# Will this change to a Trainium2 kernel pass its check?

The kernel runs 4 model parts in a row (falcon, t5enc, olmo, t5dec) on the 8 cores of one Trainium2 chip. It is written with Tile and Bass and kept as a source tree under src/, which a build step joins into one file. The check builds it, runs it in the instruction-level simulator with the race detector on, and compares the outputs with a reference. The source before the change passes.

## The change

~~~diff
--- a/src/falcon/down.py
+++ b/src/falcon/down.py
@@ -5,62 +5,48 @@
 from src.common.planner import Later, act_us, dve_us, mm_us
 from src.common.routes import ALL_ENGINES, NEAR_ENGINES, lanes_to_rank0, to_distance
 from src.falcon.config import DC, KF, NS
-def _down_order(s):
-    if s < NS - 1:
-        return [(i, 0, DC) for i in (1, 2, 3, 0)]
-    others = lambda lo, n: [(i, lo, n) for i in (1, 2, 3)]
-    own = [(0, lo, P) for lo in range(0, DC, P)]
-    return [*others(0, 256), own[0], *others(256, 128), *others(384, 128), *own[1:]]
 def plan_down(k, s):
-    rest = k.tile(f"rest{s}", [P, DC], F32, key="rest", plus=s * 2 * KB)
+    rest = k.rest[s] = k.tile(f"rest{s}", [P, DC], F32, key="rest", plus=s * 2 * KB)
     sum_base = lambda: k.nc.vector.tensor_tensor(rest[:], k.x2[s][:], k.b_down[:], ALU.add)
-    base = k.op(f"down{s}.base", {"dve": (0.6, k.scoped(f"down{s}", sum_base))}, [k.hid_ready[s][0]], 50 + s)
-    got, done = {c: base for c in range(0, DC, P)}, []
-    for n, (i, lo, width) in enumerate(_down_order(s)):
-        bank, cut, columns = ("acc", "s0", "acc", "s1")[n % 4], slice(lo, lo + width), range(lo, lo + width, P)
-        if s == NS - 1 and not i:
-            bank = "pv" if lo < 2 * P else "acc"
-        so_far = {got[c] for c in columns}
-        if i:
-            got.update(dict.fromkeys(columns, _plan_other(k, s, i, cut, bank, rest, so_far)))
-        else:
-            done.append((lo, width, _plan_own(k, s, cut, bank, rest, so_far)))
-    return done
-def _matmuls(k, s, i, cut, acc, f0, count):
-    pairs = ((k.hid[s][:, f, :], k.w_down[i][f // 4][:, f % 4, cut]) for f in range(f0, f0 + count))
-    return accumulate(k.nc, acc.opened()[:, : cut.stop - cut.start], pairs, start=f0 == 0, stop=f0 + count == KF)
-def _plan_own(k, s, cut, bank, rest, so_far):
-    name, width = f"down{s}.0.{cut.start}", cut.stop - cut.start
+    got = k.op(f"down{s}.base", {"dve": (0.6, k.scoped(f"down{s}", sum_base))}, [k.hid_ready[s][0]], 50 + s)
+    for i, bank in ((1, "acc"), (2, "s0"), (3, "acc")):
+        k.summed, k.sent = _plan_other(k, s, i, bank)
+        if s < NS - 1:
+            add = k.scoped(f"down{s}", lambda i=i: _add(k, s, i, rest[:]))
+            got = k.op(f"down{s}.{i}.add", {"dve": (dve_us(DC), add)}, [k.sent, got], 50 + s)
+    return _plan_own(k, s, got)
+def _add(k, s, i, out):
+    return k.nc.vector.tensor_tensor(out, k.rest[s][:], k.recv[s][:, i - 1, :], ALU.add)
+def _matmuls(k, s, i, acc, f0, count):
+    pairs = ((k.hid[s][:, f, :], k.w_down[i][f // 4][:, f % 4, :]) for f in range(f0, f0 + count))
+    return accumulate(k.nc, acc.opened()[:], pairs, start=f0 == 0, stop=f0 + count == KF)
+def _plan_own(k, s, got):
+    tag, bank = f"down{s}", "s1"
     acc = Later(lambda: k.tagged(bank, (P, DC), name="down"))
     steps = []
     for f0 in range(0, KF, 4):
         needs = [k.hid_ready[s][f0 // 4], k.ready_down[0][f0 // 4]]
-        steps.append((f0, mm_us(width, 4), lambda f0=f0: _matmuls(k, s, 0, cut, acc, f0, 4), needs))
-    first, prev = k.chain(name, f"down{s}", bank, steps, 50 + s)
-    final = lambda: k.nc.vector.tensor_tensor(k.final[s][:, cut], acc[:, :width], rest[:, cut], ALU.add)
-    cost = 0.1 + dve_us(width)
-    return k.op(f"{name}.final", {"dve": (cost, k.scoped(f"down{s}", final))}, [prev, *so_far], 5, closes=[first])
-def _plan_other(k, s, i, cut, bank, rest, so_far):
-    tag, lo, width = f"down{s}", cut.start, cut.stop - cut.start
+        steps.append((f0, mm_us(DC, 4), lambda f0=f0: _matmuls(k, s, 0, acc, f0, 4), needs))
+    first, prev = k.chain(f"{tag}.0", tag, bank, steps, 50 + s)
+    out = (k.final[s] if s < NS - 1 else k.rest[s])[:]
+    final = lambda: k.nc.vector.tensor_tensor(out, acc[:], k.rest[s][:], ALU.add)
+    return k.op(f"{tag}.final", {"dve": (0.1 + dve_us(DC), k.scoped(tag, final))}, [prev, got], 5, closes=[first])
+def _plan_other(k, s, i, bank):
+    tag = f"down{s}"
     acc = Later(lambda: k.tagged(bank, (P, DC), name="down"))
-    part = k.tile(f"part{s}_{i}_{lo}", [P, width], key="part", plus=((3 * s + i - 1) * DC + lo) * 2)
+    part = k.tile(f"part{s}_{i}", [P, DC], key="part", plus=(3 * s + i - 1) * DC * 2)
     def section():
         acc.open()
         done = {("act", 1): [part, acc[:]], ("pe", 1): [k.hid[s], *k.w_down[i]]}
         with k.relay.section(f"{tag}_{i}", done) as relay:
-            relay.step("pe", _matmuls(k, s, i, cut, acc, 0, KF))
+            relay.step("pe", _matmuls(k, s, i, acc, 0, KF))
             relay.wait(k.nc.scalar, "pe", 1)
-            relay.step("act", k.nc.scalar.copy(part[:], acc[:, :width]))
+            relay.step("act", k.nc.scalar.copy(part[:], acc[:]))
     deps = [*k.hid_ready[s], *k.ready_down[i]]
-    pe = k.op(f"{tag}.{i}.{lo}", {"pe": (mm_us(width, KF), k.scoped(tag, section))}, deps, 50 + s, opens=bank)
-    copied = k.op(f"{tag}.{i}.{lo}.copy", {"act": (act_us(width), lambda: None)}, [pe], 9, closes=[pe])
-    k.summed, k.sent = pe, _to_distance(k, s, i, cut, part, copied)
-    add = lambda: k.nc.vector.tensor_tensor(rest[:, cut], rest[:, cut], k.recv[s][:, i - 1, cut], ALU.add)
-    return k.op(f"{tag}.{i}.{lo}.add", {"dve": (dve_us(width), k.scoped(tag, add))}, [k.sent, *so_far], 50 + s)
-def _to_distance(k, s, i, cut, part, copied):
-    name, engines = f"part{s}_{i}_{cut.start}", ALL_ENGINES if i == 1 else NEAR_ENGINES
-    dst = k.recv[s][:, i - 1, cut]
-    return k.exchange(name, to_distance(name, engines, i, part[:], dst), "down", [dst], [copied], 8, 3.0)
+    pe = k.op(f"{tag}.{i}", {"pe": (mm_us(DC, KF), k.scoped(tag, section))}, deps, 50 + s, opens=bank)
+    copied = k.op(f"{tag}.{i}.copy", {"act": (act_us(DC), lambda: None)}, [pe], 9, closes=[pe])
+    name, engines, dst = f"part{s}_{i}", ALL_ENGINES if i == 1 else NEAR_ENGINES, k.recv[s][:, i - 1, :]
+    return pe, k.exchange(name, to_distance(name, engines, i, part[:], dst), "down", [dst], [copied], 8, 3.0)
 def plan_rows_to_all(k, s, ready, summed, sent):
     nc, tag = k.nc, f"rows{s}"
     turned = Later(lambda: k.tagged("st", (P, DC // P, P), BF16, name="rows_t"))
@@ -84,28 +70,29 @@
     q = k.op(f"{tag}.squares", {"act": (act_us(DC), k.scoped(tag, squares))}, [ready], 8)
     o = k.op(f"{tag}.out", {"dve": (0.7, k.scoped(tag, out))}, [t, q], 5, closes=[t])
     a = k.send(tag, send, [o, sent], 5, 12.0)
-    places = {0: k.final[s][:].unsqueeze(1), **{r: t[:] for r, t in k.natural[s].items()}}
-    _to_rank0(k, s, slice(0, DC), [ready, a], places)
-def _to_rank0(k, s, cut, deps, places):
-    name, width = f"natural{s}.{cut.start}", cut.stop - cut.start
-    runs = sorted(places)
-    def place(rank):
-        first = max(r for r in runs if r <= rank)
-        return places[first][:, rank - first, cut]
-    def send():
-        sets, piece = {name: range(1, 8)}, (k.final[s][:, cut], place)
-        to_rank0(k.ex, sets, [piece], own=False, lanes=lanes_to_rank0(small=width <= P), group="rows")
+    b = k.send(f"gather{s}", lambda: _send_rows(k, s), [ready, a], 5, 4.0)
+    k.op(f"store{s}", {"sp": (0.5, k.scoped(f"store{s}", lambda: _store_rows(k, s)))}, [b], 60)
+def _place(k, s, rank):
+    first = max(r for r in k.natural[s] if r <= rank)
+    return k.natural[s][first][:, rank - first, :]
+def _send_rows(k, s):
+    pieces = [(k.final[s][:], lambda rank: _place(k, s, rank))]
+    to_rank0(k.ex, {f"natural{s}": range(1, 8)}, pieces, own=False, lanes=lanes_to_rank0(small=False), group="rows")
+def _store_rows(k, s):
     pairs = []
-    for first in runs:
-        end = first + places[first].shape[1]
+    for first, places in {**k.natural[s], 0: k.final[s][:].unsqueeze(1)}.items():
+        end = first + places.shape[1]
         for lo, hi in ((first, min(end, 4)), (max(first, 4), end)):
             if lo < hi:
                 rows = slice((2 * s + lo // 4) * P, (2 * s + lo // 4 + 1) * P)
                 dst = k.prog.outs[0][rows, :].rearrange("p (c n) -> p c n", n=DC)
-                pairs.append((dst[:, lo % 4 : lo % 4 + hi - lo, cut], places[first][:, lo - first : hi - first, cut]))
-    arrived = k.send(f"gather{s}.{cut.start}", send, deps, 5, 4.0)
-    emit = k.scoped(f"store{s}", lambda: store_rows(k.tc, pairs))
-    k.op(f"store{s}.{cut.start}", {"sp": (0.5, emit)}, [arrived], 60)
-def plan_last_rows(k, s, lo, width, ready):
-    _to_rank0(k, s, slice(lo, lo + width), [ready], {0: k.rows[:]})
+                pairs.append((dst[:, lo % 4 : lo % 4 + hi - lo, :], places[:, lo - first : hi - first, :]))
+    store_rows(k.tc, pairs)
+def last_rows(k):
+    s = NS - 1
+    for i in (1, 2, 3):
+        _add(k, s, i, (k.final[s] if i == 3 else k.rest[s])[:])
+    _send_rows(k, s)
+    _store_rows(k, s)
+    k.ex.settle_all()
 
--- a/src/falcon/plan.py
+++ b/src/falcon/plan.py
@@ -11,7 +11,7 @@
     x=92, xn=100, h=108, w_qkv=124, v=148, ka=153, qa=161, pt=169, mix=181, junk=182,
     w_up2=92, w_up3=108,
     w_down1=124, w_down2=140, recv=156, part=168, rest=181,
-    nat0=81, nat1=116, nat2=76, nat2_6=123, nat2_7=180,
+    nat0=81, nat1=116, nat2=76, nat2_6=123, nat2_7=180, nat3=56, final3=63,
 )
 BANKS = dict(acc=(0, 1), s0=(2,), s1=(3,), st=(4,), pv=(6, 7))
 def plan():
--- a/src/falcon/stages.py
+++ b/src/falcon/stages.py
@@ -3,7 +3,7 @@
 from src.common.planner import Planned
 from src.falcon.attention import plan_attention, plan_exchange_mix
 from src.falcon.config import DC, NB, NS
-from src.falcon.down import plan_down, plan_last_rows, plan_rows_to_all
+from src.falcon.down import plan_down, plan_rows_to_all
 from src.falcon.mlp import plan_load_w_down, plan_load_w_up, plan_up
 from src.falcon.oproj import plan_ln2, plan_loads_o, plan_o_proj
 from src.falcon.plan import BANKS, plan
@@ -48,32 +48,29 @@
     k.planner.run()
     k.ex.settle_all()
 def down_and_rows(k, guest, landing_sums):
-    k.rows = k.tile("rows3", [P, 8, DC], key="rows", plus=3 * 8 * KB)
     k.final = [k.tile(f"final{s}", [P, DC], key="mix_src", plus=s * KB) for s in range(NS - 1)]
-    k.final.append(k.rows[:, 0, :])
+    k.final.append(k.tile(f"final{NS - 1}", [P, DC]))
     k.turned = [k.tile(f"turned{s}", [P, DC]) for s in range(NS - 1)]
     k.sums = [k.tile(f"sums{s}", [P, 1], F32) for s in range(NS - 1)]
     k.sum_cols, k.sum_rows = ([k.tile(f"sum_{name}{s}", [P, 32]) for s in range(NS - 1)] for name in ("cols", "rows"))
     for cols in k.sum_cols:
         k.nc.gpsimd.memset(cols[:], 0.0)
-    k.landing_sums = landing_sums()
+    k.landing_sums, k.rest = landing_sums(), {}
     k.xT = [k.tile(f"xT{s}", [P, 8, DC], key="rows", plus=s * 8 * KB) for s in range(NS - 1)]
-    counts = ((("nat0", 1, 7),), (("nat1", 1, 7),), (("nat2", 1, 5), ("nat2_6", 6, 1), ("nat2_7", 7, 1)))
-    k.natural = [{first: k.tile(name, [P, n, DC]) for name, first, n in slot} for slot in counts]
+    places = {"nat0": (0, 1, 7), "nat1": (1, 1, 7), "nat2": (2, 1, 5), "nat2_6": (2, 6, 1), "nat2_7": (2, 7, 1), "nat3": (3, 1, 7)}
+    k.natural = [{} for _ in range(NS)]
+    for name, (s, first, n) in places.items():
+        k.natural[s][first] = k.tile(name, [P, n, DC])
     k.recv = [k.tile(f"recv{s}", [P, 3, DC], key="recv", plus=s * 3 * KB) for s in range(NS)]
-    k.ex.open(33, [*k.recv, k.rows, *k.xT, *k.landing_sums, *(t for slot in k.natural for t in slot.values())])
-    behind_slot = guest(k, k.up_read[NS - 1][3])
-    done = {}
+    k.ex.open(24, [*k.recv, *k.xT, *k.landing_sums, *(t for slot in k.natural for t in slot.values())])
+    behind_slot, ready = guest(k, k.up_read[NS - 1][3]), {}
     for s in range(NS):
-        for lo, width, done[s] in plan_down(k, s):
-            if s < NS - 1:
-                behind_slot(s, done[s])
-            else:
-                plan_last_rows(k, s, lo, width, done[s])
+        ready[s] = plan_down(k, s)
+        if s < NS - 1:
+            behind_slot(s, ready[s])
         if s:
-            plan_rows_to_all(k, s - 1, done[s - 1], k.summed, k.sent)
+            plan_rows_to_all(k, s - 1, ready[s - 1], k.summed, k.sent)
     k.planner.run()
-    k.ex.settle_all()
     tiles = (k.xT[i // 2][:, block(i % 2, 4), :] for i in range(6))
     k.prog.next_x = NextX([t.rearrange("p c (b t) -> p (c b) t", t=P) for t in tiles], sums=k.landing_sums)
 
--- a/src/schedule.py
+++ b/src/schedule.py
@@ -1,5 +1,6 @@
 from functools import partial
 from src.common.program import program
+from src.falcon import down as falcon_down
 from src.falcon import stages as falcon
 from src.olmo import stages as olmo
 from src.t5dec import stages as t5dec
@@ -8,7 +9,7 @@
 STAGES = (
     ("falcon", falcon.up_to_hidden),
     ("falcon", falcon.down_and_rows, ("t5enc", t5enc.plan_early), ("t5enc", t5enc.landing_sums)),
-    ("t5enc", t5enc.start),
+    ("t5enc", t5enc.start, ("falcon", falcon_down.last_rows)),
     ("t5enc", t5enc.attention),
     ("t5enc", t5enc.hidden, ("olmo", olmo.load_half), ("t5dec", t5dec.load_source)),
     ("olmo", olmo.early),
--- a/src/t5enc/plan.py
+++ b/src/t5enc/plan.py
@@ -42,7 +42,8 @@
             fixed[name], at = at, at + size
     fixed |= {"g_a": 204 * KB, "g_rows": 205 * KB - 256 - 128, "own": X_AT["olmo own"]}
     fixed |= {f"ssq_in{n}": SSQ + 512 * n for n in range(3)}
-    rest = [(204 * KB + 32, 204 * KB + 896 - 256), (184 * KB, 189 * KB), (90 * KB, 92 * KB)]
+    fixed |= {"sumc0": 124 * KB, "sumc1": 124 * KB + 512, "g_m": 139 * KB}
+    rest = [(204 * KB + 32, 204 * KB + 896 - 256), (184 * KB, 187 * KB), (90 * KB, 92 * KB)]
     return Plan(fixed, [(189 * KB, SSQ), (SSQ + 2 * KB, 204 * KB), *rest], BANKS)
 def plan_first_loads(e, host, after):
     nc, rows = e.nc, e.tile("g_rows", [KD, P])
@@ -69,7 +70,7 @@
     return gain
 def weight(e, which, k, cols):
     return e.w_k[k // 8][:, k % 8, cols] if which == "w_k" else {"w_q": e.w_q, "w_v": e.w_v}[which][:, k, cols]
-def rest_loads(e):
+def load_bias(e):
     ins = e.ins
     strip = lambda h: bass.AP(ins["pos_bias"], h * NB, [[1, P], [1, STRIP]])
     loads = e.filled_parts("strip", HEADS, [P, STRIP], strip, "strips")
@@ -77,6 +78,8 @@
     e.g_m = e.tile("g_m", [P, 2])
     with e.nc.allow_non_contiguous_dma(reason="256 gains, 2 per partition"):
         e.stream.load([*loads, Load(e.g_m, ins["g_m"][:].rearrange("(m p) -> p m", p=P))])
+def rest_loads(e):
+    ins = e.ins
     rows = ins["w_o"][:, :].rearrange("(r p j) n -> p r j n", p=P, j=2)
     loads = [e.filled("w_o", [P, KD, CW], rows, lambda t: t[:].rearrange("p (r j) n -> p r j n", j=2))]
     halves = lambda key, k, n, name: e.filled_parts(
--- a/src/t5enc/stages.py
+++ b/src/t5enc/stages.py
@@ -9,7 +9,7 @@
 from src.t5enc.ffn import down, ffn_unit, ffn_up, send_hid, send_out, store_out
 from src.t5enc.oproj import ffn_columns, ffn_row, ffn_row_on_pool, ffn_stats, project_o, send_xy
 from src.t5enc.plan import (
-    RINGS, attention_tiles, early_tiles, ffn_tiles, plan, plan_first_loads, rest_loads, start_tiles,
+    RINGS, attention_tiles, early_tiles, ffn_tiles, load_bias, plan, plan_first_loads, rest_loads, start_tiles,
 )
 from src.t5enc.qkv import project_qk, project_v, row_broadcast, row_stats
 class Encoder(Layer):
@@ -39,12 +39,14 @@
     e.const.make("ones")
     nc.gpsimd.memset(e.ssq[3][:], 0.0)
     zero_one(nc, e.flip[:], [([[1, P]], 1 - P, 1)])
-def start(e):
+def start(e, last_rows):
     e.nc.scalar.preload_act_table_set("natural_log_exp_and_others")
     e.ring = e.banks(RINGS["start"])
     start_tiles(e)
+    load_bias(e)
+    run(START, start_steps(e))
+    last_rows()
     rest_loads(e)
-    run(START, start_steps(e))
     for i in range(NT):
         own_blocks(e.nc.gpsimd, e.xres[:, :, block(i)], e.xT[i], e.prog.pid(e.nc.gpsimd))
 def attention(e):
~~~

## Review

The change moves the last Falcon slot's three additions of received parts and its gather to rank 0 behind the START steps of the T5 encoder, and places nat3, final3, sumc0, sumc1 and g_m at fixed offsets. Which files does src/ hold, so that the memory plans and exchange code can be opened?

~~~text
$ wc -l src/*
     1 src/NAME
   206 src/build.py
    49 src/common/arena.py
    16 src/common/attention.py
    15 src/common/config.py
    42 src/common/constants.py
   139 src/common/exchange.py
    24 src/common/gated.py
    44 src/common/handover.py
    34 src/common/norms.py
    27 src/common/order.py
    42 src/common/pe.py
   131 src/common/planner.py
    59 src/common/program.py
    41 src/common/routes.py
    58 src/common/stream.py
   121 src/falcon/attention.py
    20 src/falcon/config.py
   110 src/falcon/down.py
   105 src/falcon/ln1.py
    45 src/falcon/mlp.py
    76 src/falcon/oproj.py
    19 src/falcon/plan.py
   118 src/falcon/qkv.py
    78 src/falcon/stages.py
   127 src/falcon/start.py
    10 src/main.py
    60 src/olmo/attention.py
    18 src/olmo/config.py
    50 src/olmo/ffn.py
    37 src/olmo/final.py
    51 src/olmo/oproj.py
    55 src/olmo/plan.py
    48 src/olmo/qkv.py
    42 src/olmo/spreads.py
   203 src/olmo/stages.py
    37 src/schedule.py
    31 src/t5dec/config.py
   106 src/t5dec/cross.py
    34 src/t5dec/ffn.py
    61 src/t5dec/memory.py
    41 src/t5dec/plan.py
    41 src/t5dec/project.py
   107 src/t5dec/selfatt.py
   145 src/t5dec/stages.py
    41 src/t5enc/attention.py
    21 src/t5enc/config.py
    80 src/t5enc/ffn.py
    57 src/t5enc/oproj.py
   113 src/t5enc/plan.py
    45 src/t5enc/qkv.py
   164 src/t5enc/stages.py
  3445 total
~~~

The listing named 52 files, with src/common/exchange.py at 139 lines and src/t5enc/plan.py at 113. How does the exchange code handle open and arrival counts, now that settle_all runs inside last_rows?

~~~text
$ cat -n src/common/exchange.py | sed -n '1,80p'
1	from contextlib import ExitStack
2	import concourse.bass as bass
3	from concourse import mybir
4	from src.common.config import CHIP, ENG, N_CORES
5	from src.common.routes import ARMS, address, mask_of, rank_of
6	BY_SENDER = dict(repeat="R p f -> S p R f")
7	ROWS = dict(repeat="R p f -> S (R p) f")
8	SPREAD = dict(repeat="R (i j) f -> S (R i) (j f)", sizes={"i": 16, "j": 8})
9	TOKENS = dict(rearrange="R (S t) c -> S (t R) c")
10	TOKENS_STACKED = dict(rearrange="R (S t) c -> S (R t) c")
11	OWN_SENDS = "own sends"
12	class Group:
13	    def __init__(self, slot):
14	        self.slot, self.due, self.sources = slot, dict.fromkeys(range(N_CORES), 0), {r: [] for r in range(N_CORES)}
15	class Exchange:
16	    def __init__(self, tc):
17	        self.tc, self.cc = tc, None
18	    def open(self, slots, landing, alternate=False):
19	        self.close()
20	        self.landing, self.block = [t[:] for t in landing], ExitStack()
21	        self.cc = self.block.enter_context(
22	            self.tc.collective(
23	                replica_groups=CHIP, sems=slots, shared_outs=self.landing, alternate_barrier_sems=alternate
24	            )
25	        )
26	        self.slots, self.owed, self.groups, self.sent, self.over, self.taken = {}, {}, {}, {}, [], 0
27	    def close(self):
28	        if self.cc is not None:
29	            self.settle_all()
30	            assert self.taken == len(self.cc.sems) and not self.owed, (self.taken, list(self.owed))
31	            self.block.close()
32	            self.cc = None
33	    def land(self, *tiles):
34	        self.landing.extend(t[:] for t in tiles)
35	    def slot(self, name):
36	        if name not in self.slots:
37	            if self.over and name[0] != "settled":
38	                self.slots[name] = self.over.pop(0)
39	            else:
40	                assert self.taken < len(self.cc.sems), f"{name}: the block has {self.taken} semaphores"
41	                self.slots[name], self.taken = self.cc.sems[self.taken], self.taken + 1
42	        return self.slots[name]
43	    def reuse(self, *names):
44	        self.over += [self.slots[name] for name in names]
45	    def _group(self, name):
46	        if name not in self.groups:
47	            self.groups[name] = Group(self.slot(("settled", name)))
48	        return self.groups[name]
49	    def _owe(self, name, rank, count, aps):
50	        counts, zones = self.owed.setdefault(name, (dict.fromkeys(range(N_CORES), 0), []))
51	        counts[rank] += count
52	        zones.extend(ap for ap in aps if not any(ap is one for one in zones))
53	    def broadcast(self, name, dst, src, pattern, group=None):
54	        one = group and self._group(group)
55	        count = self.cc.remote_dma_broadcast_einops(
56	            dst, src, remote_sem=self.slot(name), local_sem=one.slot if one else None, **pattern
57	        )
58	        trigger = self.cc.last_trigger.ins
59	        self.sent.setdefault(name, []).append(trigger)
60	        self.tc.add_to_no_dep_group(OWN_SENDS, trigger)
61	        for rank in range(N_CORES):
62	            self._owe(name, rank, count, [dst])
63	            if one:
64	                one.due[rank] += self.tc.nc.gpsimd.remote_dma_broadcast_local_sem_inc
65	                one.sources[rank].append(src)
66	    def send(self, plan, group=None, then=None, engines=(ENG.Pool,), forget=False):
67	        one, seen = group and self._group(group), set()
68	        steps = {rank: plan(rank) for rank in range(N_CORES)}
69	        for rank, sends in steps.items():
70	            for name, moves in sends:
71	                self.slot(name)
72	                for lanes, _, dsts in moves:
73	                    for to, dst in dsts:
74	                        self._owe(name, to, len(lanes), [dst])
75	        for arm in self.tc.SwitchCoreId(list(engines), n=ARMS):
76	            rank = rank_of(arm)
77	            for name, moves in steps[rank]:
78	                transfers, taken = [], 0
79	                for lanes, src, dsts in moves:
80	                    mask = mask_of(lanes)
~~~

Exchange.open calls close, and line 30 asserts that every semaphore of the block is taken and nothing is owed, so 24 must be exact. How do settle and settle_all behave in the rest of this file?

~~~text
$ cat -n src/common/exchange.py | sed -n '80,139p'
80	                    mask = mask_of(lanes)
81	                    assert not mask & taken, (name, rank, lanes)
82	                    taken |= mask
83	                    to = []
84	                    for core, dst in dsts:
85	                        rid, pnc = address(arm, core, mask)
86	                        to.append(bass.Dst(dst, rid=rid, pnc=pnc, write_sem=self.slot(name).sem))
87	                    transfers.append(bass.RemoteDMATransfer(dma_engine_mask=mask, srcs=[src], dsts=to))
88	                    if one and rank not in seen:
89	                        one.sources[rank].append(src)
90	                sent = self.cc.remote_dma_fused(transfers, local_sem=one.slot if one else None)
91	                if forget:
92	                    self.tc.declare_no_dep(sent.ins, group=OWN_SENDS, reason="no bytes in common with them")
93	                if one and rank not in seen:
94	                    one.due[rank] += taken.bit_count()
95	            seen.add(rank)
96	            if then:
97	                then(rank)
98	    def arrive(self, name, aps=None, hold=False):
99	        counts, zones = self.owed.pop(name)
100	        assert len(set(counts.values())) == 1, (name, counts)
101	        return self.cc.wait_inc(
102	            self.slot(name), counts[0], acquire=zones if aps is None else aps, block_collective=hold
103	        )
104	    def arrive_at(self, rank, name, aps):
105	        return self.cc.wait_inc(self.slot(name), self.owed[name][0][rank], acquire=aps)
106	    def forget_owed(self, names):
107	        for name in names:
108	            self.owed.pop(name, None)
109	    def exchange(self, name, dst, src, pattern, group=None):
110	        self.broadcast(name, dst, src, pattern, group)
111	        return self.arrive(name)
112	    def settle(self, name):
113	        group = self.groups[name]
114	        due, group.due = group.due, dict.fromkeys(range(N_CORES), 0)
115	        sources, group.sources = group.sources, {r: [] for r in range(N_CORES)}
116	        if len(set(due.values())) == 1:
117	            every = []
118	            for ap in (ap for r in range(N_CORES) for ap in sources[r]):
119	                if not any(ap is one for one in every):
120	                    every.append(ap)
121	            self._settled(group, due[0], every)
122	        elif any(due.values()):
123	            for arm in self.tc.SwitchCoreId([ENG.Pool], n=ARMS):
124	                self._settled(group, due[rank_of(arm)], sources[rank_of(arm)])
125	    def _settled(self, group, count, sources):
126	        if count:
127	            self.cc.wait_inc(group.slot, count, acquire_for_writing=sources, block_collective=True)
128	    def settle_all(self, but=()):
129	        for name in self.groups:
130	            if name not in but:
131	                self.settle(name)
132	    def forget(self, name, inst):
133	        for trigger in self.sent[name]:
134	            every = mybir.DependencyQuery.ANY_SYNC
135	            self.tc.declare_no_dep(inst.ins, trigger, query=every, reason="the arrivals cover this core's own block")
136	        return inst
137	    def forget_all(self, inst):
138	        self.tc.declare_no_dep(inst.ins, group=OWN_SENDS, reason="the arrivals cover this core's own block")
139	        return inst
~~~

Where does the T5 encoder's stages file open its own block relative to start?

~~~text
$ cat -n src/t5enc/stages.py | sed -n '1,80p'
1	from src.common.config import CW, KD, P, block
2	from src.common.constants import zero_one
3	from src.common.exchange import BY_SENDER
4	from src.common.handover import NextX, own_blocks
5	from src.common.order import run
6	from src.common.program import Layer
7	from src.t5enc.attention import attend, normalize, scores, softmax, transpose_mix, transpose_p
8	from src.t5enc.config import DH, NF, NT, N_HID, N_NEXT, N_SEND, SSQ_GROUPS, T
9	from src.t5enc.ffn import down, ffn_unit, ffn_up, send_hid, send_out, store_out
10	from src.t5enc.oproj import ffn_columns, ffn_row, ffn_row_on_pool, ffn_stats, project_o, send_xy
11	from src.t5enc.plan import (
12	    RINGS, attention_tiles, early_tiles, ffn_tiles, plan, plan_first_loads, rest_loads, start_tiles,
13	)
14	from src.t5enc.qkv import project_qk, project_v, row_broadcast, row_stats
15	class Encoder(Layer):
16	    def __init__(self, prog):
17	        super().__init__(prog, "t5enc", plan())
18	        self.rows, self.hid_all = {}, {}
19	    def next_bank(self):
20	        return self.ring.next([P, 512], name="ring")
21	def plan_early(e, host, after):
22	    early_tiles(e)
23	    gain = plan_first_loads(e, host, after)
24	    host.op("t5enc.constants", {"dve": (0.5, lambda: constants(e))}, [after], prio=95)
25	    host.op("t5enc.late_constants", {"pool": (4.0, lambda: late_constants(e))}, [after], prio=95)
26	    return gain
27	def landing_sums(e):
28	    e.ssq = [e.tile(f"ssq_in{n}", [P, 8 * 32 * len(SSQ_GROUPS[n])]) for n in range(3)]
29	    for ssq in e.ssq:
30	        e.nc.gpsimd.memset(ssq[:], 0.0)
31	    return [ssq[:, 0 : 8 * 32] for ssq in e.ssq]
32	def constants(e):
33	    nc = e.nc
34	    for col in (*e.ssqcol, e.colf):
35	        nc.vector.memset(col[:], 0.0)
36	    nc.vector.memset(e.v[:, :, :, DH : DH + 1], 1.0)
37	def late_constants(e):
38	    nc = e.nc
39	    e.const.make("ones")
40	    nc.gpsimd.memset(e.ssq[3][:], 0.0)
41	    zero_one(nc, e.flip[:], [([[1, P]], 1 - P, 1)])
42	def start(e):
43	    e.nc.scalar.preload_act_table_set("natural_log_exp_and_others")
44	    e.ring = e.banks(RINGS["start"])
45	    start_tiles(e)
46	    rest_loads(e)
47	    run(START, start_steps(e))
48	    for i in range(NT):
49	        own_blocks(e.nc.gpsimd, e.xres[:, :, block(i)], e.xT[i], e.prog.pid(e.nc.gpsimd))
50	def attention(e):
51	    attention_tiles(e)
52	    e.ex.open(24, [*e.mix, *e.ssq, e.own])
53	    attention_banks(e)
54	    e.ring = e.banks(RINGS["attention"])
55	    e.s = [e.bank("s", [P, 1024], n=n) for n in range(2)]
56	    run(ATTENTION, attention_steps(e))
57	def hidden(e, halves, sources):
58	    attention_banks(e)
59	    ffn_tiles(e)
60	    e.steps = {**attention_steps(e), **feed_forward_steps(e), "L": halves, "E": sources}
61	    e.ring = e.banks(RINGS["hand_over"])
62	    run(HAND_OVER, e.steps)
63	    e.ring = e.banks(RINGS["ffn"])
64	    run(HIDDEN, e.steps)
65	def rows(e, next_transposes):
66	    e.prog.next_x = NextX([e.rows[i][:].rearrange("p r c -> p (r c)") for i in range(N_NEXT)], e.own)
67	    e.prog.next_x.behind = e.hid_all[NT - 1][:]
68	    run(ROWS, {**e.steps, "I": next_transposes})
69	def last_stores(e):
70	    run(LAST_STORES, e.steps)
71	def attention_banks(e):
72	    e.pt_bank, e.o_bank = [e.bank("pt", [P, 512], n=n) for n in range(2)], e.bank("o", [P, 512])
73	def start_steps(e):
74	    evacs = []
75	    return {
76	        "U": lambda s: row_stats(e, s),
77	        "R": lambda i: row_broadcast(e, e.split[:, 2 * i : 2 * i + 2], e.rb[:, block(i)]),
78	        "K": lambda i: evacs.append(project_qk(e, "w_k", i)),
79	        "E": lambda i: evacs.pop(0)(),
80	        "Q": lambda i: project_qk(e, "w_q", i)(),
~~~

The diff places sumc0 at 124 KB, sumc1 at 124 KB + 512 and g_m at 139 KB. Which T5 encoder tiles have fixed offsets, and which regions serve as its free space?

~~~text
$ cat -n src/t5enc/plan.py | sed -n '1,80p'
1	from concourse import bass
2	from src.common.arena import X_AT, Plan
3	from src.common.config import ALU, BF16, CW, D, F32, KB, KD, P, block
4	from src.common.planner import Later, dve_us
5	from src.common.stream import Load, by_blocks
6	from src.t5enc.config import (
7	    DH, FC, HEADS, NB, NF, NT, N_HID, N_NEXT, N_PB, N_PT, N_SEND, N_SN, N_XY, SSQ_GROUPS, STRIP, T,
8	)
9	SBUF = dict(
10	    w_g=0,
11	    strips=20,
12	    w_u=56,
13	    w_o=76, qt=84, kt=87,
14	    w_k=92, w_q=100, w_v=108,
15	    w_d=164,
16	)
17	MIX = 92 * KB
18	HID = (116 * KB, 126 * KB, 92 * KB, 102 * KB)
19	XYRAW = 136 * KB
20	SSQ = 189 * KB + 1344
21	SN = X_AT["olmo"]
22	PB = SN + N_SN * T * 4
23	PT = PB + N_PB * T * 2
24	BANKS = dict(pt=(0, 1), o=2, s=(4, 6))
25	RINGS = dict(start=(5, 2, 4, 3, 0, 1, 6, 7), attention=(3,), hand_over=(4, 5, 6, 7, 3), ffn=range(8))
26	def plan():
27	    fixed = {name: at * KB for name, at in SBUF.items()}
28	    for i in range(6):
29	        fixed |= {f"xy{i}": X_AT["t5enc"] + 4 * KB * i, f"mix{i}": MIX + 4 * KB * i, f"rows{i}": SN + 4 * KB * i}
30	        fixed[f"hid_all{i}"] = HID[i % N_HID]
31	    fixed |= {f"sn{n}": SN + T * 4 * n for n in range(N_SN)}
32	    fixed |= {f"pb{n}": PB + T * 2 * n for n in range(N_PB)}
33	    fixed |= {f"pt{n}": PT + T * 2 * n for n in range(N_PT)}
34	    fixed["xyraw"] = XYRAW
35	    at = 20 * KB
36	    for names, size in (
37	        (("gu0", "gu1", "gu2"), 4 * P), (("gl0", "gl1", "gl2"), 2 * P), (("rb2_0", "rb2_1"), 4 * P),
38	        (("hid0", "hid1", "hid2"), 10 * P), (("sst0", "sst1"), 512),
39	        ([f"outp{n}" for n in range(NT)], 2 * CW),
40	    ):
41	        for name in names:
42	            fixed[name], at = at, at + size
43	    fixed |= {"g_a": 204 * KB, "g_rows": 205 * KB - 256 - 128, "own": X_AT["olmo own"]}
44	    fixed |= {f"ssq_in{n}": SSQ + 512 * n for n in range(3)}
45	    rest = [(204 * KB + 32, 204 * KB + 896 - 256), (184 * KB, 189 * KB), (90 * KB, 92 * KB)]
46	    return Plan(fixed, [(189 * KB, SSQ), (SSQ + 2 * KB, 204 * KB), *rest], BANKS)
47	def plan_first_loads(e, host, after):
48	    nc, rows = e.nc, e.tile("g_rows", [KD, P])
49	    halves = e.filled_parts("w_k", 2, [P, 8, CW], lambda n: by_blocks(e.ins["w_k"][block(n, D // 2), :]), "w_k")
50	    w_q, w_v = (e.filled(name, [P, KD, CW], by_blocks(e.ins[name])) for name in ("w_q", "w_v"))
51	    e.w_k, e.w_q, e.w_v, e.g_a = [one.tile for one in halves], w_q.tile, w_v.tile, e.tile("g_a", [P, KD])
52	    emit = lambda: e.stream.soft(rows[:], e.ins["g_a"][:].rearrange("(k p) -> k p", p=P))
53	    loaded = host.op("t5enc.g_rows", {"pool": (1.0, emit)}, [after], 54, lag=16.0)
54	    turned = Later(lambda: host.tagged("st", (P, KD), BF16, name="gains_t"))
55	    turn = lambda: nc.tensor.transpose(turned.open()[:], rows[:], e.const.ident[0:KD, 0:KD])
56	    t = host.op("t5enc.turn_gains", {"pe": (0.1, turn)}, [loaded], 49, opens="st")
57	    copy = lambda: nc.vector.tensor_copy(e.g_a[:], turned[:])
58	    gains = host.op("t5enc.gains", {"dve": (0.1, copy)}, [t], 5, closes=[t])
59	    def gained(w, k, lo, n):
60	        by = e.g_a[:, k : k + n].unsqueeze(2).broadcast_to([P, n, CW])
61	        return lambda: nc.vector.tensor_tensor(w[:, lo : lo + n, :], w[:, lo : lo + n, :], by, ALU.mult)
62	    weights = ((("w_k", 0.5, halves[0], 0), ("w_k", 0.5, halves[1], 8)), (("w_q", 1.0, w_q, 0), ("w_v", 1.0, w_v, 0)))
63	    ready = {(n, k): host.load(f"t5enc.{n}{k}", size, [one], [after], prio=55) for n, size, one, k in sum(weights, ())}
64	    def gain(slot, behind):
65	        for n, _, one, k in weights[slot - 1] if slot else ():
66	            for lo in range(0, one.tile.shape[1], 2):
67	                ways = {"dve": (dve_us(2 * CW), gained(one.tile, k + lo, lo, 2))}
68	                host.op(f"t5enc.{n}{k + lo}.gained", ways, [ready[n, k], gains, behind], 95)
69	    return gain
70	def weight(e, which, k, cols):
71	    return e.w_k[k // 8][:, k % 8, cols] if which == "w_k" else {"w_q": e.w_q, "w_v": e.w_v}[which][:, k, cols]
72	def rest_loads(e):
73	    ins = e.ins
74	    strip = lambda h: bass.AP(ins["pos_bias"], h * NB, [[1, P], [1, STRIP]])
75	    loads = e.filled_parts("strip", HEADS, [P, STRIP], strip, "strips")
76	    e.bias = [one.tile for one in loads]
77	    e.g_m = e.tile("g_m", [P, 2])
78	    with e.nc.allow_non_contiguous_dma(reason="256 gains, 2 per partition"):
79	        e.stream.load([*loads, Load(e.g_m, ins["g_m"][:].rearrange("(m p) -> p m", p=P))])
80	    rows = ins["w_o"][:, :].rearrange("(r p j) n -> p r j n", p=P, j=2)
~~~

The diff gives nat3 offset 56 KB and final3 offset 63 KB. Which other Falcon tiles lie near these offsets in the plan?

~~~text
$ cat -n src/falcon/plan.py | sed -n '1,19p'
1	from src.common.arena import X_AT, Plan
2	from src.common.config import KB
3	SBUF = dict(
4	    w_up0=0, w_up1=16,
5	    x_late=0,
6	    h_in=16,
7	    w_o=32, mix_in=48,
8	    h2=64,
9	    x2=80,
10	    mix_src=88,
11	    x=92, xn=100, h=108, w_qkv=124, v=148, ka=153, qa=161, pt=169, mix=181, junk=182,
12	    w_up2=92, w_up3=108,
13	    w_down1=124, w_down2=140, recv=156, part=168, rest=181,
14	    nat0=81, nat1=116, nat2=76, nat2_6=123, nat2_7=180,
15	)
16	BANKS = dict(acc=(0, 1), s0=(2,), s1=(3,), st=(4,), pv=(6, 7))
17	def plan():
18	    fixed = {name: at * KB for name, at in SBUF.items()}
19	    return Plan({**fixed, "rows": X_AT["t5enc"]}, [(189 * KB, 204 * KB), (91 * KB, 92 * KB)])
~~~

Falcon's plan keeps final0 to final2 from 88 KB, kt lies at 87 KB, and the removed settle_all preceded START. Hazards: kt over unsettled sources, sumc or g_m overwritten, Pool order. Which sources does Falcon's rows sending give to a group that the moved settle_all covers?

~~~text
$ cat -n src/falcon/down.py | sed -n '44,110p'
44	    tag, lo, width = f"down{s}", cut.start, cut.stop - cut.start
45	    acc = Later(lambda: k.tagged(bank, (P, DC), name="down"))
46	    part = k.tile(f"part{s}_{i}_{lo}", [P, width], key="part", plus=((3 * s + i - 1) * DC + lo) * 2)
47	    def section():
48	        acc.open()
49	        done = {("act", 1): [part, acc[:]], ("pe", 1): [k.hid[s], *k.w_down[i]]}
50	        with k.relay.section(f"{tag}_{i}", done) as relay:
51	            relay.step("pe", _matmuls(k, s, i, cut, acc, 0, KF))
52	            relay.wait(k.nc.scalar, "pe", 1)
53	            relay.step("act", k.nc.scalar.copy(part[:], acc[:, :width]))
54	    deps = [*k.hid_ready[s], *k.ready_down[i]]
55	    pe = k.op(f"{tag}.{i}.{lo}", {"pe": (mm_us(width, KF), k.scoped(tag, section))}, deps, 50 + s, opens=bank)
56	    copied = k.op(f"{tag}.{i}.{lo}.copy", {"act": (act_us(width), lambda: None)}, [pe], 9, closes=[pe])
57	    k.summed, k.sent = pe, _to_distance(k, s, i, cut, part, copied)
58	    add = lambda: k.nc.vector.tensor_tensor(rest[:, cut], rest[:, cut], k.recv[s][:, i - 1, cut], ALU.add)
59	    return k.op(f"{tag}.{i}.{lo}.add", {"dve": (dve_us(width), k.scoped(tag, add))}, [k.sent, *so_far], 50 + s)
60	def _to_distance(k, s, i, cut, part, copied):
61	    name, engines = f"part{s}_{i}_{cut.start}", ALL_ENGINES if i == 1 else NEAR_ENGINES
62	    dst = k.recv[s][:, i - 1, cut]
63	    return k.exchange(name, to_distance(name, engines, i, part[:], dst), "down", [dst], [copied], 8, 3.0)
64	def plan_rows_to_all(k, s, ready, summed, sent):
65	    nc, tag = k.nc, f"rows{s}"
66	    turned = Later(lambda: k.tagged("st", (P, DC // P, P), BF16, name="rows_t"))
67	    def turn():
68	        t = turned.open()
69	        transposes(nc, ((t[:, b, :], k.final[s][:, block(b)]) for b in range(DC // P)), k.const.ident[:])
70	    def squares():
71	        square_sums(nc, k.turned[s][:], k.final[s][:], k.sums[s][:])
72	    def out():
73	        nc.vector.tensor_copy(k.turned[s][:].rearrange("p (b t) -> p b t", t=P), turned[:])
74	        in_two(nc.vector, k.sum_cols[s][:, 0:2], k.sums[s][:])
75	        nc.vector.transpose(k.sum_rows[s][:], k.sum_cols[s][:])
76	    def send():
77	        columns_to_all(k.ex, tag, k.xT[s][:], k.turned[s][:], group="rows")
78	        k.ex.arrive(tag)
79	        landing = k.landing_sums[s].rearrange("p (r c) -> p r c", r=8)
80	        for n in range(2):
81	            columns_to_all(k.ex, f"sums{s}", landing[n:P:32], k.sum_rows[s][n:P:32, :], group="rows")
82	        k.ex.arrive(f"sums{s}", [k.landing_sums[s]])
83	    t = k.op(f"{tag}.turn", {"pe": (mm_us(P, 4), k.scoped(tag, turn))}, [ready, summed], 49, opens="st")
84	    q = k.op(f"{tag}.squares", {"act": (act_us(DC), k.scoped(tag, squares))}, [ready], 8)
85	    o = k.op(f"{tag}.out", {"dve": (0.7, k.scoped(tag, out))}, [t, q], 5, closes=[t])
86	    a = k.send(tag, send, [o, sent], 5, 12.0)
87	    places = {0: k.final[s][:].unsqueeze(1), **{r: t[:] for r, t in k.natural[s].items()}}
88	    _to_rank0(k, s, slice(0, DC), [ready, a], places)
89	def _to_rank0(k, s, cut, deps, places):
90	    name, width = f"natural{s}.{cut.start}", cut.stop - cut.start
91	    runs = sorted(places)
92	    def place(rank):
93	        first = max(r for r in runs if r <= rank)
94	        return places[first][:, rank - first, cut]
95	    def send():
96	        sets, piece = {name: range(1, 8)}, (k.final[s][:, cut], place)
97	        to_rank0(k.ex, sets, [piece], own=False, lanes=lanes_to_rank0(small=width <= P), group="rows")
98	    pairs = []
99	    for first in runs:
100	        end = first + places[first].shape[1]
101	        for lo, hi in ((first, min(end, 4)), (max(first, 4), end)):
102	            if lo < hi:
103	                rows = slice((2 * s + lo // 4) * P, (2 * s + lo // 4 + 1) * P)
104	                dst = k.prog.outs[0][rows, :].rearrange("p (c n) -> p c n", n=DC)
105	                pairs.append((dst[:, lo % 4 : lo % 4 + hi - lo, cut], places[first][:, lo - first : hi - first, cut]))
106	    arrived = k.send(f"gather{s}.{cut.start}", send, deps, 5, 4.0)
107	    emit = k.scoped(f"store{s}", lambda: store_rows(k.tc, pairs))
108	    k.op(f"store{s}.{cut.start}", {"sp": (0.5, emit)}, [arrived], 60)
109	def plan_last_rows(k, s, lo, width, ready):
110	    _to_rank0(k, s, slice(lo, lo + width), [ready], {0: k.rows[:]})
~~~

The rows sending at src/falcon/down.py lines 77, 81 and 97 uses group rows, so final0 and final1 at 88 to 90 KB are sources under kt at 87 to 90 KB. How does Tile release a tile placed by offset, and can a wait naming final0 follow kt?

~~~text
$ grep -rnE 'offset=|acquire_for_writing|releas(e|ed|es) .{0,80}(tile|slot)|overlap.{0,80}tile|stale' docs/trainium-docs/programming-models/02-tile.md
(library or docs, not printed)
~~~

By line 48 of 02-tile.md, the first write of a tile placed with offset= comes after the last uses of whichever tiles were written there before, so the late settle may be that last use for final0 and final1. Do lines 46 to 68 say how a cycle is met?

~~~text
$ cat -n docs/trainium-docs/programming-models/02-tile.md | sed -n '46,68p'
(library or docs, not printed)
~~~

What writes kt in START, ahead of last_rows' additions?

~~~text
$ cat -n src/t5enc/qkv.py | sed -n '1,45p'
1	from src.common.config import ALU, AX, CW, D, KD, P, block
2	from src.common.norms import in_two, inv_root, inv_root_act, times_rows
3	from src.common.pe import accumulate, column_to_all, project_T
4	from src.t5enc.config import DH, HEADS, RMS_EPS
5	from src.t5enc.plan import weight
6	def row_stats(e, s):
7	    two, columns = slice(2 * s, 2 * s + 2), e.sumc[s % 2]
8	    e.nc.vector.transpose(*(t.rearrange("p (r c) -> p r c", c=32) for t in (columns[:], e.sums[s])))
9	    by_tile = columns[:].rearrange("p (g r c) -> p g r c", g=2, c=32)[:, :, :, 0:2]
10	    e.nc.vector.tensor_reduce(out=e.ssx[:, two], in_=by_tile, axis=AX.XY, op=ALU.add)
11	    split = e.split[:, 4 * s : 4 * s + 4].rearrange("p (i n) -> p i n", n=2)
12	    inv_root_act(e.nc, e.rstd[:, two], e.ssx[:, two], 1.0 / D, RMS_EPS)
13	    in_two(e.nc.vector, split, e.rstd[:, two])
14	def rows_of(e, col, out_rows):
15	    e.nc.vector.transpose(e.rowf[:], col[:])
16	    for q in range(4):
17	        e.nc.gpsimd.partition_broadcast(
18	            out_rows[:, 32 * q : 32 * q + 32], e.rowf[32 * q : 32 * q + 1, :], channels=P
19	        )
20	def rstd_of(e, ssq, rstd, split=None):
21	    inv_root(e.nc, rstd, ssq, 1.0 / D, RMS_EPS, e.const.minus_half[:, 0:1])
22	    if split is not None:
23	        in_two(e.nc.gpsimd, split, rstd)
24	def row_broadcast(e, split, out_row):
25	    bank = e.next_bank()
26	    column_to_all(e.nc, bank[:, 0:P], [split[:, n : n + 1] for n in range(2)], e.const.ident[:])
27	    e.nc.vector.tensor_copy(out_row, bank[:, 0:P])
28	def project_qk(e, which, i):
29	    bank, x = e.next_bank(), lambda k: e.xT[i][:, k, :]
30	    project_T(e.nc, lambda m: bank[:, block(m)], lambda k, m: weight(e, which, k, block(m)), x)
31	    return lambda: scale_qk(e, which, i, bank)
32	def scale_qk(e, which, i, bank):
33	    nc = e.nc
34	    out = (e.qt if which == "w_q" else e.kt)[:, :, block(i)]
35	    ps = bank[:, 0 : 2 * P].rearrange("p (m t) -> p m t", m=2)
36	    if which == "w_q":
37	        rb = e.rb[:, block(i)].unsqueeze(1).broadcast_to([P, 2, P])
38	        nc.vector.scalar_tensor_tensor(out, ps[:, :, ::-1], 0.125, rb[:, :, ::-1], ALU.mult, ALU.mult)
39	    else:
40	        times_rows(nc, out, ps, e.rb[:, block(i)])
41	def project_v(e, b):
42	    bank = e.next_bank()
43	    accumulate(e.nc, bank[:, 0:CW], ((e.xT[b][:, k, :], weight(e, "w_v", k, slice(0, CW))) for k in range(KD)))
44	    values = bank[:, 0:CW].rearrange("p (h d) -> p h d", h=HEADS)
45	    return lambda: e.nc.vector.tensor_scalar(e.v[:, b, :, 0:DH], values, e.rstd[:, b : b + 1], None, ALU.mult)
~~~

qkv.py line 40 writes kt through times_rows(nc, ...), whose engine these lines did not show, and last_rows' additions are on nc.vector by the diff. Where in lib/concourse is acquire_for_writing described, or counted as a use of the named bytes?

~~~text
$ grep -rnE 'acquire_for_writing(:|=\(|`)|for ap in .*acquire|(acquire|synchronizes).*(as written|a write|writes|is a use|counts as)' lib/concourse
(library or docs, not printed)
~~~

In lib/concourse/tile.py, wait_inc takes acquire_for_writing as a keyword (line 733). Is the wait itself an access that keeps final0's bytes until the settle?

~~~text
$ cat -n lib/concourse/tile.py | sed -n '727,806p'
(library or docs, not printed)
~~~

By the docstring of wait_inc (tile.py lines 742 to 747), this core's later writes of the buffers in acquire_for_writing wait, and with block_collective=True a wait on a slot of the block executes on Pool. Still open are the engine of times_rows, the free space, later loads against g_m, and Pool order.

## Verdict

1. The change drops settle_all after k.planner.run() in down_and_rows and puts it at the end of last_rows, behind START, which writes kt.
2. The final tiles of slots 0 to 2 lie from 88 KB in steps of 1 KB; kt starts at 87 KB (t5enc/plan.py line 13). Final is the source of a group rows send (down.py lines 96 and 97). Before, settle_all ended these sends ahead of kt.
3. Now settle names final0 and final1 in acquire_for_writing (exchange.py lines 116 to 127) after kt is written. 02-tile.md line 48 makes kt's first write wait for the last use of tiles written earlier on its bytes. That use is likely the settle.
4. The settle counts the send of final3, which an addition on nc.vector writes after START. The write of kt (qkv.py line 40, likely on DVE) stands ahead of it, so the waits form a cycle.
5. The asserted count: nine part sends become three and four natural sends become one, so 33 - 6 - 3 = 24, which fits. The next block opens in attention (stages.py line 52). sumc is written at qkv.py line 8 and read at line 10, in START. rest3 starts at 187 KB, where the shortened span ends.
6. Open: g_m against later loads, free space, Pool order.

Forecast: deadlock.

## The check

~~~text
tile_stack_falcon_t5_olmo_t5dec.py: 50 modules, 3280 lines
E   concourse.bass_interp.DeadlockException: Deadlock detected!
E   Tile ssx_11635 (needed by I-11727, InstTensorReduce from src/t5enc/qkv.py:10) is waiting for a slot of tag 'offset=208832 bytes=32 bufs=1 align_bytes=32' of pool 'arena' (bufs=1); live tiles on the bytes of that tag's free slots: sum_rows1_6800.
E   If tiles on the same bytes must be live at the same time, give one of them other bytes, for example with offset= or a larger ring window.
Core 0 deadlocked waiting for tile slot ssx_11635 (space=SB, bytes=4096, tag=Some("offset=208832 bytes=32 bufs=1 align_bytes=32_arena_95")) in I-11727
(cores stuck: [0]; every core's waits and its program are in check.log)
1 failed
~~~

## Finding the cause

The build stopped because sum_rows1 still held the bytes of ssx, needed at src/t5enc/qkv.py line 10; sum_rows1 is a source of the rows group. Which instructions in check.log wait at src/common/exchange.py line 127, and what do they wait for?

~~~text
$ grep -rnE 'sum_rows1|final1_|exchange.py:1(17|21|27)|live tiles' check.log
461:Core 0, ins I-12315, InstRemoteWaitInc from src/common/exchange.py:127 deadlocked waiting for instruction I-12073, InstRemoteDMAHostgenTriggerAnt from src/common/exchange.py:90 to start in instruction I-12315
462:Core 0, ins I-12315, InstRemoteWaitInc from src/common/exchange.py:127 deadlocked waiting for instruction I-12048, InstRemoteDMAHostgenTriggerAnt from src/common/exchange.py:90 to start in instruction I-12315
463:Core 0, ins I-12315, InstRemoteWaitInc from src/common/exchange.py:127 deadlocked waiting for instruction I-12199, InstRemoteDMAHostgenTriggerAnt from src/common/exchange.py:90 to start in instruction I-12315
464:Core 0, ins I-12315, InstRemoteWaitInc from src/common/exchange.py:127 deadlocked waiting for instruction I-12174, InstRemoteDMAHostgenTriggerAnt from src/common/exchange.py:90 to start in instruction I-12315
465:Core 0, ins I-12315, InstRemoteWaitInc from src/common/exchange.py:127 deadlocked waiting for instruction I-12023, InstRemoteDMAHostgenTriggerAnt from src/common/exchange.py:90 to start in instruction I-12315
466:Core 0, ins I-12315, InstRemoteWaitInc from src/common/exchange.py:127 deadlocked waiting for instruction I-11998, InstRemoteDMAHostgenTriggerAnt from src/common/exchange.py:90 to start in instruction I-12315
467:Core 0, ins I-12315, InstRemoteWaitInc from src/common/exchange.py:127 deadlocked waiting for instruction I-12149, InstRemoteDMAHostgenTriggerAnt from src/common/exchange.py:90 to start in instruction I-12315
468:Core 0, ins I-12315, InstRemoteWaitInc from src/common/exchange.py:127 deadlocked waiting for instruction I-12124, InstRemoteDMAHostgenTriggerAnt from src/common/exchange.py:90 to start in instruction I-12315
469:Core 0, ins I-12315, InstRemoteWaitInc from src/common/exchange.py:127 deadlocked waiting for instruction I-11973, InstRemoteDMAHostgenTriggerAnt from src/common/exchange.py:90 to start in instruction I-12315
470:Core 0, ins I-12315, InstRemoteWaitInc from src/common/exchange.py:127 deadlocked waiting for instruction I-12099, InstRemoteDMAHostgenTriggerAnt from src/common/exchange.py:90 to start in instruction I-12315
471:Core 0, ins I-12315, InstRemoteWaitInc from src/common/exchange.py:127 deadlocked waiting for instruction I-12074, InstRemoteWaitInc from src/common/exchange.py:105 to start in instruction I-12315
472:Core 0, ins I-12315, InstRemoteWaitInc from src/common/exchange.py:127 deadlocked waiting for instruction I-12200, InstRemoteDMAHostgenTriggerAnt from src/common/exchange.py:90 to start in instruction I-12315
473:Core 0, ins I-12315, InstRemoteWaitInc from src/common/exchange.py:127 deadlocked waiting for instruction I-12049, InstRemoteDMAHostgenTriggerAnt from src/common/exchange.py:90 to start in instruction I-12315
474:Core 0, ins I-12315, InstRemoteWaitInc from src/common/exchange.py:127 deadlocked waiting for instruction I-12024, InstRemoteWaitInc from src/common/exchange.py:105 to start in instruction I-12315
[cut]
~~~

check.log lines 461 to 474 show the settle I-12315 (src/common/exchange.py line 127) waiting for triggers from line 90 and waits from line 105 to start; they did not list every live tile. Does settling the earlier sends ahead of START free their sources, and is the second settle accepted?

The build names ssx, first written at src/t5enc/qkv.py line 10, waiting for bytes on which sum_rows1 is live. sum_rows1 is a source of the rows sends, and settle names the group's sources in acquire_for_writing (src/common/exchange.py line 127). The change removed k.ex.settle_all() after k.planner.run() in down_and_rows and left it at the end of last_rows, which runs after START. So the last use of sum_rows1 comes after START, while ssx must be written in START. The settle I-12315 waits for sends and waits of lines 90 and 105 (check.log lines 461 to 474), among them likely the gather of last_rows, whose additions stand behind START on the vector engine. The waits form a cycle.

~~~diff
--- a/src/falcon/stages.py
+++ b/src/falcon/stages.py
@@ -71,6 +71,7 @@
         if s:
             plan_rows_to_all(k, s - 1, ready[s - 1], k.summed, k.sent)
     k.planner.run()
+    k.ex.settle_all()
     tiles = (k.xT[i // 2][:, block(i % 2, 4), :] for i in range(6))
     k.prog.next_x = NextX([t.rearrange("p c (b t) -> p (c b) t", t=P) for t in tiles], sums=k.landing_sums)
 
~~~

The build likely gets past ssx and the check likely passes: the first settle releases the sources of the planned sends before START, and the settle in last_rows then names the source of the last gather alone. The additions and the gather of the last slot stay behind START. A remaining risk is another shared tile.

~~~text
tile_stack_falcon_t5_olmo_t5dec.py: 50 modules, 3281 lines
Relative error of output 0 in the simulator: 4.741e-03
Relative error of output 1 in the simulator: 6.374e-03
Relative error of output 2 in the simulator: 7.238e-03
Relative error of output 3 in the simulator: 8.209e-03
1 passed
~~~

## Why

The change removed k.ex.settle_all() after k.planner.run() in src/falcon/stages.py and left the settling of the "rows" group to the end of last_rows, behind START. A settle (src/common/exchange.py, line 127) names the group's sources in acquire_for_writing, and sum_rows1 is one of them. START writes ssx at src/t5enc/qkv.py, line 10, and the build stopped there with sum_rows1 live on its bytes; I-12315, a wait of line 127, was held by sends and waits yet to start. With settle_all restored ahead of START and the one in last_rows kept, the check passed. The runs do not isolate whether final0 and final1 under kt would also have stopped the build. In these runs, the build failed with the planned rows sends settled behind START, which writes a tile on a source's bytes, and held with them settled ahead of it.

Read before the verdict: src/common/exchange.py:1-80, src/common/exchange.py:80-139, src/t5enc/stages.py:1-80, src/t5enc/plan.py:1-80, src/falcon/plan.py:1-19, src/falcon/down.py:44-110, docs/trainium-docs/programming-models/02-tile.md:46-68, src/t5enc/qkv.py:1-45, lib/concourse/tile.py:727-806.
